# Will this change to a Trainium2 kernel pass its check?

The kernel runs 3 model parts in a row (ditl, mixerb, mamba370) on the 8 cores of one Trainium2 chip. It is written with Tile and Bass and kept as a source tree under src/, which a build step joins into one file. The check builds it, runs it in the instruction-level simulator with the race detector on, and compares the outputs with a reference. The source before the change passes.

## The change

~~~diff
--- a/src/schedule.py
+++ b/src/schedule.py
@@ -189,9 +189,10 @@
     scan.mix(ctx, 0)
     scan.weigh(ctx, 2)
     scan.weigh(ctx, 3)
+    warm.fill(ctx, 2)
     scan.mix(ctx, 1)
     mamba_proj.gate_silu(ctx, z)
-    warm.fill(ctx, 3)
+    warm.fill(ctx, 4)
     scan.finish(ctx, 0)
     scan.finish(ctx, 1)
     ditl_out.store(ctx)
~~~

## Review

The diff adds a call warm.fill(ctx, 2) between scan.weigh and scan.mix(ctx, 1) and raises the later fill from 3 to 4. Where is warm.fill defined, and which other lines of src/ call or mention warm?

~~~text
$ grep -rnE warm src
src/ditl/norm_mid.py:1:from src.common import norm, warm
src/ditl/norm_mid.py:9:    warm.fill(ctx, 3)
src/schedule.py:2:from src.common import arena, consts, fold, vectors, warm
src/schedule.py:46:    warm.fill(ctx, 20)
src/schedule.py:67:    warm.fill(ctx, 3)
src/schedule.py:91:    warm.fill(ctx, 10)
src/schedule.py:92:    begun = warm.fill(ctx, 1, sb("d.h2G1")[:, 0].rearrange("p k t -> p (k t)"))
src/schedule.py:132:            warm.fill(ctx, 5, h[:])
src/schedule.py:133:        begun = warm.fill(ctx, 1, hG[:, 0, 0])
src/schedule.py:145:            warm.fill(ctx, 4)
src/schedule.py:154:            warm.fill(ctx, 6, sb("m.part11")[:])
src/schedule.py:170:    warm.fill(ctx, 7, sb("s.nT")[:].rearrange("p k t -> p (k t)"))
src/schedule.py:194:    warm.fill(ctx, 3)
src/common/warm.py:3:    bank, ones = ctx.bank(BANK, name="warm"), ctx.sb("c.ones")
~~~

The grep showed src/common/warm.py line 3 taking a bank named warm, without the line of the definition, and listed the callers in src/schedule.py and src/ditl/norm_mid.py. What does warm.fill write, in which bank, and what does its count govern?

~~~text
$ cat -n src/common/warm.py | sed -n '1,40p'
1	BANK = 7
2	def fill(ctx, count, after=None, cols=512):
3	    bank, ones = ctx.bank(BANK, name="warm"), ctx.sb("c.ones")
4	    for i in range(count):
5	        rhs = ones[:, 0:cols] if after is None or i else after
6	        inst = ctx.nc.tensor.matmul(bank[:, 0 : rhs.shape[1]], ctx.sb("c.ident")[:], rhs, start=True, stop=True)
7	    return inst
~~~

warm.fill issues count tensor matmuls into bank 7 named warm, reading c.ident and, by default, 512 columns of c.ones; if after is given, the first matmul reads after instead (src/common/warm.py lines 1-7). What stands around the new call in src/schedule.py, and which tiles or banks do those neighbouring steps name?

~~~text
$ cat -n src/schedule.py | sed -n '140,215p'
140	            mamba_loads.weights(ctx)
141	            mamba_loads.out(ctx)
142	            down.down(ctx, LOW, ((0, 0), (0, 1)), (2, 3))
143	        else:
144	            low = ditl_out.total(ctx, LOW, 0)
145	            warm.fill(ctx, 4)
146	        channel.up(ctx, n)
147	        channel.quarter(ctx, n, banks)
148	        if n:
149	            ditl_out.finish(ctx, LOW, low)
150	            ditl_out.send(ctx)
151	        channel.down(ctx, n)
152	        if n:
153	            nc.scalar.preload_act_table_set("natural_log_exp_and_others")
154	            warm.fill(ctx, 6, sb("m.part11")[:])
155	        else:
156	            down.down(ctx, LOW, ((1, 0),), (2,))
157	            mamba_prep.skip(ctx, 6)
158	        x = channel.fold(ctx, n)
159	        if n == 0:
160	            xb = sb("m.xb")
161	            nc.scalar.copy(xb[:], x[:, 0:384])
162	    return x
163	def mamba(ctx, x):
164	    nc, sb, ex = ctx.nc, ctx.sb, ctx.exchange
165	    mamba_norm.normalize(ctx, x)
166	    mamba_norm.send(ctx)
167	    channel.fold_rows(ctx, 1, 2)
168	    ex.open({"y1": [sb("m.y1G")], "part0": [sb("s.partG0")], "part1": [sb("s.partG1")], "y2": [sb("s.y2G")]})
169	    mixer_out.send(ctx)
170	    warm.fill(ctx, 7, sb("s.nT")[:].rearrange("p k t -> p (k t)"))
171	    steps.start(ctx)
172	    nc.scalar.preload_act_table(ACT.Exp)
173	    mamba_proj.features(ctx, KEY)
174	    steps.run(ctx)
175	    mamba_proj.features(ctx, VAL)
176	    key = mamba_proj.conv(ctx, KEY)
177	    val = mamba_proj.conv(ctx, VAL)
178	    mamba_proj.silu(ctx, KEY, key)
179	    exponents = scan.exponents(ctx)
180	    mamba_proj.silu(ctx, VAL, val)
181	    steps.columns(ctx)
182	    scan.link(ctx)
183	    scan.scaled_values(ctx)
184	    for h in range(4):
185	        scan.fade(ctx, h, exponents)
186	    z = mamba_proj.gates(ctx)
187	    scan.weigh(ctx, 0)
188	    scan.weigh(ctx, 1)
189	    scan.mix(ctx, 0)
190	    scan.weigh(ctx, 2)
191	    scan.weigh(ctx, 3)
192	    scan.mix(ctx, 1)
193	    mamba_proj.gate_silu(ctx, z)
194	    warm.fill(ctx, 3)
195	    scan.finish(ctx, 0)
196	    scan.finish(ctx, 1)
197	    ditl_out.store(ctx)
198	    mixer_out.store(ctx)
199	    mamba_out.partial(ctx)
200	    mamba_out.finish(ctx)
201	    mamba_out.send(ctx)
202	    mamba_out.store(ctx)
~~~

The same lines leave open who else takes bank 7 and how ctx.bank allocates. Which lines of src/ define or call ctx.bank, and with which bank numbers?

~~~text
$ grep -rnE 'bank\(|BANK' src
src/ditl/down.py:13:    banks = [ctx.bank(b, name="down") for b in banks]
src/ditl/proj.py:4:    b, rows = ctx.bank(bank, name="own"), sb("d.rows")[:].rearrange("t (b j n) -> t j b n", j=2, n=128)
src/ditl/proj.py:14:        bank, b = ctx.bank(1 + c, name="o"), slice(2 * c, 2 * c + 2)
src/ditl/norm_in.py:33:    bank = ctx.bank(3 + k % 4, (P, 512), BF16, "xT")
src/ditl/mod.py:9:    b = ctx.bank(bank, name="modp")
src/ditl/mod.py:25:    b = ctx.bank(bank, (P, 2, 8), F32, "modc")
src/ditl/mod.py:34:    b = ctx.bank(bank, name="modr")
src/ditl/mod.py:44:        b, at = ctx.bank(bank, name="modr"), slice(512 * c, 512 * c + 512)
src/ditl/norm_mid.py:11:    banks = [ctx.bank(4 + half, (P, 2, P), BF16, "n2T") for half in range(2)]
src/ditl/up.py:15:    ctx.pipeline.run(f"ff_up{half}{tiles[0]}", steps, [ctx.bank(b, name="up") for b in banks], [h2, wup, vec], [(hid, len(steps))])
src/ditl/scores.py:2:S_BANKS = ((3, 4, 5, 6), (0, 1, 2, 3))
src/ditl/scores.py:3:T_BANKS = ((4, 5, 6, 0), (1, 2, 3, 4))
src/ditl/scores.py:7:        bank = ctx.bank(S_BANKS[h][m], name="s")
src/ditl/scores.py:15:        bank = ctx.bank(T_BANKS[h][n], name="sT")
src/ditl/attend.py:4:    av, recip = ctx.bank(5 + h, (P, 4, 65), F32, "av"), sb("d.recip")[:, h]
src/ditl/attend.py:12:    bank = ctx.bank(0, (P, 4, P), BF16, "mixT")
src/ditl/qkv.py:5:        self.q, self.k, self.v = ctx.bank(0, name="q"), ctx.bank(1, name="k"), ctx.bank(2, (P, 4, P), F32, "v")
src/ditl/out.py:10:    b = ctx.bank(bank, name="ff")
src/mixerb/channel.py:4:HT_BANK, UP_BANKS, DOWN_BANKS, FOLD_BANK = 4, (1, 2, 3), (4, 2), 1
src/mixerb/channel.py:16:    bank = ctx.bank(HT_BANK, (P, 6, P), BF16, "hT")
src/mixerb/channel.py:29:    banks = [ctx.bank(b, (P, P), name="up") for b in UP_BANKS]
src/mixerb/channel.py:47:    banks = [ctx.bank(b, name="dn") for b in DOWN_BANKS]
src/mixerb/channel.py:54:    bank = ctx.bank(FOLD_BANK, name="xx")
src/mixerb/channel.py:59:    out, cols = ctx.bank(bank, name="xr"), ctx.sb(f"m.partG{n}")[:].rearrange("p j (b n) -> p b j n", n=128)
src/mixerb/token.py:4:U_BANKS, X_BANKS = (0, 1, 2, 3, 4), (5, 6)
src/mixerb/token.py:14:    banks = [ctx.bank(b, name="tu") for b in U_BANKS]
src/mixerb/token.py:18:    banks = [ctx.bank(b, name="x") for b in X_BANKS]
src/mixerb/prep.py:17:    b = ctx.bank(bank, (P, 6), F32, "bup")
src/common/norm.py:8:    both = ctx.bank(bank, (P, 4), F32, "join")
src/common/warm.py:1:BANK = 7
src/common/warm.py:3:    bank, ones = ctx.bank(BANK, name="warm"), ctx.sb("c.ones")
src/common/arena.py:3:BANK = 2048
src/common/arena.py:41:    def bank(self, index, shape=(P, 512), dtype=F32, name="bank"):
src/common/arena.py:44:        return self.psum.tile(list(shape), dtype, name=tag, tag=tag, offset=index * BANK)
src/common/vectors.py:8:    b = ctx.bank(bank, (P, n), BF16, "vec")
src/common/context.py:10:    def bank(self, *args, **kwargs):
src/common/context.py:11:        return self.arena.bank(*args, **kwargs)
src/mamba370/proj.py:4:U_BANKS, CONV_BANKS, Z_BANK = {KEY: 1, VAL: 2}, {KEY: 3, VAL: 4}, 7
src/mamba370/proj.py:11:    b = ctx.bank(bank, (P, 2, 256), F32, "pair")
src/mamba370/proj.py:16:    ctx.nc.vector.tensor_copy(ctx.sb("s.u")[:, f : f + 2, 4:260], pair(ctx, U_BANKS[f], 128 * f)[:])
(57 lines in all)
~~~

Bank 7 is also Z_BANK in src/mamba370/proj.py line 4, and the new fill at src/schedule.py line 192 precedes gate_silu(ctx, z), line 194 of the changed file. The hazard is a bank 7 claim while z is unread: a refused order, a cycle of waits, or a stale read. Where do gates write z and gate_silu read it?

~~~text
$ cat -n src/mamba370/proj.py | sed -n '1,70p'
1	from src.common.types import ACT, F32, OP, P
2	from src.mamba370.config import GATE
3	VAL, KEY = 0, 2
4	U_BANKS, CONV_BANKS, Z_BANK = {KEY: 1, VAL: 2}, {KEY: 3, VAL: 4}, 7
5	def moving(ctx, k):
6	    return ctx.sb("s.nG")[:, :, k, :].rearrange("p r (a i) -> p a r i", a=2)
7	def multiply(ctx, out, weights):
8	    for k in range(6):
9	        ctx.nc.tensor.matmul(out, weights[:, k], moving(ctx, k), start=k == 0, stop=k == 5)
10	def pair(ctx, bank, at):
11	    b = ctx.bank(bank, (P, 2, 256), F32, "pair")
12	    for i in range(2):
13	        multiply(ctx, b[:, i], ctx.sb("s.w")[:, :, at + 128 * i : at + 128 * i + 128])
14	    return b
15	def features(ctx, f):
16	    ctx.nc.vector.tensor_copy(ctx.sb("s.u")[:, f : f + 2, 4:260], pair(ctx, U_BANKS[f], 128 * f)[:])
17	def conv(ctx, f):
18	    nc, bank = ctx.nc, ctx.bank(CONV_BANKS[f], (P, 2, 256), F32, "conv")
19	    for i in range(2):
20	        for j in range(4):
21	            nc.tensor.matmul(bank[:, i], ctx.sb("s.diag")[:, 4 * (f + i) + j], ctx.sb("s.u")[:, f + i, 1 + j : 257 + j], start=j == 0, stop=j == 3)
22	    nc.scalar.activation(ctx.sb("s.th")[:, f : f + 2], bank[:], ACT.Tanh)
23	    return bank
24	def silu(ctx, f, bank):
25	    ctx.nc.vector.scalar_tensor_tensor(ctx.sb("s.uT")[:, f : f + 2], ctx.sb("s.th")[:, f : f + 2], 1.0, bank[:], OP.add, OP.mult)
26	def gates(ctx):
27	    return pair(ctx, Z_BANK, GATE)
28	def gate_silu(ctx, bank):
29	    th = ctx.sb("s.th")[:, 4:6]
30	    ctx.nc.scalar.activation(th, bank[:], ACT.Tanh, scale=0.5)
31	    ctx.nc.vector.scalar_tensor_tensor(ctx.sb("s.gate")[:], th, 1.0, bank[:], OP.add, OP.mult)
~~~

The tile z sits in bank 7 as pair, and gate_silu reads it twice (src/mamba370/proj.py lines 30-31). The grep for banks showed ctx.bank served by src/common/arena.py lines 41-44 as psum.tile with tag and offset index*BANK. The src lines leave the rule for explicit offsets unstated. Which pages of docs/ describe what happens to an older tile when a newer one claims the same bytes, and what a later read of the older tile does?

~~~text
$ grep -rnE 'overlap|explicit offset|offset=|released|stale|deadlock' docs
(library or docs, not printed)
~~~

The grep pointed to docs/trainium-docs/programming-models/02-tile.md line 29, which names offset= and refers to a section on tile offsets; it did not give the rule. Which lines of 02-tile.md carry that section?

~~~text
$ grep -rnE '[Oo]ffset' docs/trainium-docs/programming-models/02-tile.md
(library or docs, not printed)
~~~

Line 48 of 02-tile.md says that the first write of a tile with an offset waits for the last use of tiles written earlier on those bytes; it does not show two-engine cycles. What do weigh, mix and finish put on which engine, and where are they defined?

~~~text
$ grep -rnE . src/mamba370/scan.py
1:from src.common.types import ACT, BF16, F32, OP, P
2:RUN_BANKS, LINK_BANK, V_BANK, MIX_BANKS = (0, 5, 6, 1), 3, 4, (2, 3)
3:def exponents(ctx):
4:    nc, sb = ctx.nc, ctx.sb
5:    run, neg, minus = sb("s.runT"), sb("s.neg"), sb("s.minus")
6:    banks = [ctx.bank(b, (P, 384), F32, "runb") for b in RUN_BANKS]
7:    for at, src, masked in ((slice(0, 256), slice(0, 256), slice(0, 128)), (slice(256, 384), slice(128, 256), slice(256, 384))):
8:        for h, bank in enumerate(banks):
9:            row = slice(32 * h, 32 * h + 1)
10:            nc.tensor.matmul(bank[:, at], minus[row, :], run[row, src], start=True, stop=False)
11:        for bank in banks:
12:            nc.tensor.matmul(bank[:, masked], sb("c.ident")[:], neg[:], start=False, stop=True)
13:    return banks
14:def fade(ctx, h, banks):
15:    for a, at in ((0, slice(0, 256)), (1, slice(256, 384))):
16:        ctx.nc.scalar.activation(ctx.sb("s.fade")[:, h, at], banks[h][:, at], ACT.Exp, bias=ctx.sb("s.col")[:, a, 4 + h : 5 + h])
17:def link(ctx):
18:    nc, sb = ctx.nc, ctx.sb
19:    put, get = sb("s.uT")[:, 2], sb("s.uT")[:, 3]
20:    bank = ctx.bank(LINK_BANK, (P, 384), F32, "link")
21:    nc.tensor.matmul(bank[:, 0:256], put[:, 0:128], get, start=True, stop=True)
22:    nc.tensor.matmul(bank[:, 256:384], put[:, 128:256], get[:, 128:256], start=True, stop=True)
23:    nc.vector.tensor_copy(sb("s.link")[:], bank[:])
24:def scaled_values(ctx):
25:    nc, sb = ctx.nc, ctx.sb
26:    bank = ctx.bank(V_BANK, (P, 2, 256), BF16, "vT")
27:    for a in range(2):
28:        for f in range(2):
29:            nc.tensor.transpose(bank[:, a, 128 * f : 128 * f + 128], sb("s.uT")[:, f, 128 * a : 128 * a + 128], sb("c.ident")[:])
30:    split = lambda ap: ap.rearrange("p t (h e) -> p t h e", e=64)
31:    nc.vector.tensor_tensor(split(sb("s.vd")[:]), split(bank[:]), sb("s.col")[:, :, 0:4].unsqueeze(3).to_broadcast([P, 2, 4, 64]), OP.mult)
32:def weigh(ctx, h):
33:    fade = ctx.sb("s.fade")[:, h]
34:    ctx.nc.vector.tensor_tensor(fade, fade, ctx.sb("s.link")[:], OP.mult)
35:def mix(ctx, f):
36:    nc, sb = ctx.nc, ctx.sb
37:    fades, vd = sb("s.fade"), sb("s.vd")
38:    bank = ctx.bank(MIX_BANKS[f], (P, 256), F32, "mix")
39:    for q in range(2):
40:        h, e = 2 * f + q, slice(64 * q, 64 * q + 64)
(48 lines in all)
~~~

The grep output shows weigh as one vector operation (src/mamba370/scan.py lines 32-34) and stops inside mix at line 40. What do lines 35-48 show of the instructions in mix after its matmuls and of finish, in particular any read of s.gate or of a mix bank?

~~~text
$ cat -n src/mamba370/scan.py | sed -n '35,48p'
35	def mix(ctx, f):
36	    nc, sb = ctx.nc, ctx.sb
37	    fades, vd = sb("s.fade"), sb("s.vd")
38	    bank = ctx.bank(MIX_BANKS[f], (P, 256), F32, "mix")
39	    for q in range(2):
40	        h, e = 2 * f + q, slice(64 * q, 64 * q + 64)
41	        src = slice(64 * h, 64 * h + 64)
42	        nc.tensor.matmul(bank[e, :], vd[:, 0, src], fades[:, h, 0:256], start=True, stop=False)
43	        nc.tensor.matmul(bank[e, 128:256], vd[:, 1, src], fades[:, h, 256:384], start=False, stop=True)
44	    nc.vector.scalar_tensor_tensor(sb("s.mix")[:, f], sb("s.uT")[:, f], sb("s.skip")[:, f : f + 1], bank[:], OP.mult, OP.add)
45	def finish(ctx, f):
46	    nc, sb = ctx.nc, ctx.sb
47	    nc.vector.scalar_tensor_tensor(sb("s.gm")[:, f], sb("s.gate")[:, f], 0.5, sb("s.mix")[:, f], OP.mult, OP.mult)
48	    nc.scalar.activation(sb("s.gm2")[:, f], sb("s.gm")[:, f], ACT.Square)
~~~

Mix ends with a vector operation that reads the bank its tensor matmuls wrote (src/mamba370/scan.py lines 42-44). If both engines keep program order, fill waits on gate_silu, behind mix(1) on vector, whose matmuls stand behind fill. Where does src/ set the scheduling mode or reorder instructions?

~~~text
$ grep -rnE 'schedul|TileContext|priority|reorder|tc\.' src
src/main.py:1:from src import schedule
src/main.py:3:    return schedule.shard_spec()
src/main.py:5:    schedule.run(tc, ins, outs)
src/schedule.py:20:        stack.enter_context(tc.manual_schedule(engines={ENG.PE, ENG.Activation, ENG.DVE, ENG.Pool, ENG.SP}))
src/common/arena.py:46:    sbuf = stack.enter_context(tc.tile_pool(name="arena", bufs=1))
src/common/arena.py:47:    psum = stack.enter_context(tc.tile_pool(name="banks", bufs=1, space=PSUM))
src/common/stream.py:5:        self.tc, self.nc, self.turn, self.ids = tc, tc.nc, 0, {}
src/common/stream.py:6:        self.ring = [tc.alloc_semaphore(f"stream{i}") for i in range(RING)]
src/common/stream.py:16:        with self.tc.tile_critical(name=f"burst{self.turn}", done=done) as section:
src/common/stream.py:21:            self.tc.add_manual_dep(section, hold.ins.name, info, reason="hold the stream")
src/common/order.py:5:    ctx.tc.add_manual_dep(inst.ins, earlier.ins.name, info, reason="order")
src/common/exchange.py:10:        self.block = self.tc.collective(replica_groups=GROUP, shared_outs=outs, sems=len(channels))
src/common/context.py:6:        self.tc, self.nc, self.ins, self.outs, self.arena = tc, tc.nc, ins, outs, arena
src/common/pipeline.py:4:        self.tc, self.nc = tc, tc.nc
src/common/pipeline.py:5:        self.filled = tc.alloc_semaphore("pipe_pe")
src/common/pipeline.py:6:        self.emptied = {ENG.Activation: tc.alloc_semaphore("pipe_act"), ENG.DVE: tc.alloc_semaphore("pipe_dve")}
src/common/pipeline.py:17:        with self.tc.tile_critical(name=name, done=done):
~~~

Line 20 of src/schedule.py opens tc.manual_schedule for PE, Activation, DVE, Pool and SP. Which lines of 02-tile.md define manual_schedule, and what do they say of the order that an engine keeps and of an instruction stuck at its head?

~~~text
$ grep -rnE 'manual_schedule|program order|Deadlock' docs/trainium-docs/programming-models/02-tile.md
(library or docs, not printed)
~~~

Lines 184 and 206 of 02-tile.md say listed engines issue in written order, and that the compile stops with a deadlock where the pool slot wanted by one instruction is freed by nothing but a later one of its own engine; this case spans engines. Does the region opened at src/schedule.py line 20 cover the call of mamba?

~~~text
$ cat -n src/schedule.py | sed -n '1,60p'
1	from contextlib import ExitStack
2	from src.common import arena, consts, fold, vectors, warm
3	from src.common.context import Ctx
4	from src.common.types import ACT, ENG
5	from src.ditl.config import HIGH, LOW
6	from src.mamba370.proj import KEY, VAL
7	from src.ditl import attend, config as ditl_config, down, loads as ditl_loads, mod, norm_in, norm_mid, out as ditl_out, plan as ditl_plan, proj, qkv, scores, up
8	from src.mamba370 import config as mamba_config, loads as mamba_loads, norm_in as mamba_norm, out as mamba_out, plan as mamba_plan
9	from src.mamba370 import prep as mamba_prep, proj as mamba_proj, scan, steps
10	from src.mixerb import channel, config as mixer_config, gather, loads as mixer_loads, out as mixer_out, plan as mixer_plan, prep as mixer_prep, token
11	STAGES = ["start", "d.norm", "d.qkv", "d.attn", "d.proj", "d.ffn", "d.out", "m.tok0", "m.ch0", "m.tok1", "m.ch1", "s.proj", "s.scan", "s.out"]
12	def shard_spec():
13	    return {**ditl_config.SPEC, **mixer_config.SPEC, **mamba_config.SPEC}
14	def run(tc, ins, outs):
15	    with ExitStack() as stack:
16	        sbuf, psum = arena.open_pools(stack, tc)
17	        last = STAGES[-1]
18	        regions = consts.regions(last) + fold.regions(last) + ditl_plan.regions() + mixer_plan.regions() + mamba_plan.regions()
19	        ctx = Ctx(tc, ins, outs, arena.Arena(sbuf, psum, regions, STAGES))
20	        stack.enter_context(tc.manual_schedule(engines={ENG.PE, ENG.Activation, ENG.DVE, ENG.Pool, ENG.SP}))
21	        ditl_start(ctx)
22	        ditl_attention(ctx)
23	        ditl_feed_forward(ctx)
24	        mamba(ctx, mixer(ctx))
25	        ctx.exchange.close()
26	def ditl_start(ctx):
27	    nc, sb, ex = ctx.nc, ctx.sb, ctx.exchange
28	    ctx.stream.pid(nc.vector)
29	    ditl_loads.first(ctx)
30	    nc.scalar.preload_act_table(ACT.Exp)
31	    consts.build(ctx)
32	    mamba_prep.constants(ctx)
33	    fold.build(ctx)
34	    mod.silu(ctx)
35	    ex.open({
36	        "mod0": [sb("d.modg0")], "mod1": [sb("d.modg1")], "mix": [sb("d.mixG")], "h21": [sb("d.h2G1")], "h20": [sb("d.h2G0")],
37	        "part1": [sb("d.partG1")], "x0": [sb("m.xG0")], "h0": [sb("m.hG0")],
38	    })
39	    mod.partial(ctx, 0, 0, nc.scalar.copy)
40	    mod.gather(ctx, 0)
41	    ex.arrive("mod0")
42	    ditl_loads.proj(ctx)
43	    ditl_loads.up(ctx)
44	    ctx.stream.burst(mamba_loads.small(ctx) + mixer_loads.small(ctx, 0) + mixer_loads.small(ctx, 1))
45	    mixer_loads.up(ctx, 0)
46	    warm.fill(ctx, 20)
47	    norm_in.stats(ctx)
48	    norm_in.normalize(ctx)
49	    vectors.columns(ctx, "d.vec", 2)
50	    mod.bias(ctx)
51	    mod.columns(ctx, 1, sb("d.mod01"), 0)
52	    project = qkv.Project(ctx)
53	    for k in range(8):
54	        norm_in.transpose(ctx, k)
55	        if k > 2:
56	            project.add(k - 3)
57	    for k in range(5, 8):
58	        project.add(k)
59	    mod.partial(ctx, 1, 3, nc.scalar.copy)
60	    mod.partial(ctx, 2, 4, nc.scalar.copy)
~~~

Lines 19-25 of src/schedule.py show mamba running inside the manual region, with PE, Activation and DVE listed. With bank 7 held until the read of z by gate_silu, does the check end in a cycle of waits?

## Verdict

1. The change puts warm.fill(ctx, 2) ahead of scan.mix(ctx, 1) and gate_silu(ctx, z), and raises the later fill from 3 to 4. The fill claims bank 7 and writes it with nc.tensor matmuls (src/common/warm.py lines 1-6). z lies in the same bank (Z_BANK, src/mamba370/proj.py lines 4 and 27).
2. Before, the fill at src/schedule.py line 194 followed gate_silu at line 193, so both reads of z (proj.py lines 30-31) stood ahead of it, and its wait could be met.
3. Now the fill's first write still waits for the last use of z (02-tile.md line 48). This closes a data race and a stale read of z. The last read on the vector engine is proj.py line 31.
4. That operation stands behind the vector operation of mix(1), scan.py line 44, which reads the bank written by the tensor matmuls of lines 42-43. Those matmuls stand behind the fill.
5. The manual schedule at src/schedule.py line 20 covers mamba and lists PE and DVE, so both keep written order (02-tile.md line 184). The cycle is fill, gate_silu, vector part of mix(1), matmuls of mix(1), fill.
6. The fourth matmul of the later fill adds no tile. The weightiest risk is this cycle, and it fires, likely during scheduling.

Forecast: deadlock.

## The check

~~~text
tile_stack_ditl_mixerb_mamba370.py: 44 modules, 1400 lines
E   concourse.bass_interp.DeadlockException: Deadlock detected!
E   Tile warm128_1775 (needed by I-1776, InstMatmult from src/common/warm.py:6) is waiting for a slot of tag 'warm128' (without tag= or offset=, a tile's tag is its name) of pool 'banks' (bufs=1); live tiles on the bytes of that tag's free slots: pair126_1751.
E   If tiles on the same bytes must be live at the same time, give one of them other bytes, for example with offset= or a larger ring window.
Core 0 deadlocked waiting for tile slot warm128_1775 (space=PSUM, bytes=262144, tag=Some("warm128_banks_98")) in I-1776
(cores stuck: [0]; every core's waits and its program are in check.log)
1 failed
~~~

## Finding the cause

The check ended in a scheduler deadlock: warm128 at src/common/warm.py line 6 waits for bytes held by pair126, the tile z. A cure keeps the early fill but in a bank free then. Which banks do the files of src/mamba370 claim?

~~~text
$ grep -rnE 'bank\(|BANKS? ?[,=]|pair\(ctx|_BANK' src/mamba370
src/mamba370/proj.py:4:U_BANKS, CONV_BANKS, Z_BANK = {KEY: 1, VAL: 2}, {KEY: 3, VAL: 4}, 7
src/mamba370/proj.py:10:def pair(ctx, bank, at):
src/mamba370/proj.py:11:    b = ctx.bank(bank, (P, 2, 256), F32, "pair")
src/mamba370/proj.py:16:    ctx.nc.vector.tensor_copy(ctx.sb("s.u")[:, f : f + 2, 4:260], pair(ctx, U_BANKS[f], 128 * f)[:])
src/mamba370/proj.py:18:    nc, bank = ctx.nc, ctx.bank(CONV_BANKS[f], (P, 2, 256), F32, "conv")
src/mamba370/proj.py:27:    return pair(ctx, Z_BANK, GATE)
src/mamba370/norm_in.py:11:    total = ctx.bank(3, (P, 1), F32, "ms")
src/mamba370/norm_in.py:16:    turned = ctx.bank(4, (P, 3, P), BF16, "nT")
src/mamba370/steps.py:3:DT_BANK, COL_BANK = 0, 2
src/mamba370/steps.py:7:    bank = ctx.bank(DT_BANK, (P, 256), F32, "dt")
src/mamba370/steps.py:21:    bank = ctx.bank(COL_BANK, (P, 2, 8), F32, "col")
src/mamba370/scan.py:2:RUN_BANKS, LINK_BANK, V_BANK, MIX_BANKS = (0, 5, 6, 1), 3, 4, (2, 3)
src/mamba370/scan.py:6:    banks = [ctx.bank(b, (P, 384), F32, "runb") for b in RUN_BANKS]
src/mamba370/scan.py:20:    bank = ctx.bank(LINK_BANK, (P, 384), F32, "link")
src/mamba370/scan.py:26:    bank = ctx.bank(V_BANK, (P, 2, 256), BF16, "vT")
src/mamba370/scan.py:38:    bank = ctx.bank(MIX_BANKS[f], (P, 256), F32, "mix")
src/mamba370/out.py:4:SS_BANK, OUT_BANKS, Y_BANK, SS2_BANK = 1, (4, 5, 6, 0), 2, 3
src/mamba370/out.py:12:            bank, at = ctx.bank(OUT_BANKS[2 * a + c], name="o"), AT[a] + 512 * c
src/mamba370/out.py:26:    part, ss = sb("s.part"), ctx.bank(SS_BANK, (P, 2), F32, "ss")
src/mamba370/out.py:35:    bank, ss = ctx.bank(Y_BANK, name="y2"), ctx.bank(SS2_BANK, (P, 2), F32, "ss2")
src/mamba370/prep.py:33:    b = ctx.bank(bank, (P, 2), F32, "skip")
~~~

Bank 0 has a runb tile that fade(ctx, 0) reads at src/mamba370/scan.py line 16, ahead of mix(0), and its next listed claim is in OUT_BANKS of src/mamba370/out.py line 4. Does the early fill in bank 0 let the check pass?

The message names warm128, first written by the matmul at src/common/warm.py line 6, waiting for bytes held by pair126, the z tile in bank 7 (src/mamba370/proj.py lines 4 and 27). The added warm.fill(ctx, 2) before scan.mix(ctx, 1) claims bank 7 while gate_silu, whose vector operation at proj.py line 31 reads z last, comes later. PE in manual order holds the matmuls of mix(1) behind that fill; the vector operation at scan.py line 44 needs those matmuls and stands ahead of the one at proj.py line 31. The cycle closes. Bank 0 is free there: its runb tile is read by fade(ctx, 0), whose result weigh(ctx, 0) and mix(ctx, 0) need before the fill.

~~~diff
--- a/src/common/warm.py
+++ b/src/common/warm.py
@@ -1,6 +1,6 @@
 BANK = 7
-def fill(ctx, count, after=None, cols=512):
-    bank, ones = ctx.bank(BANK, name="warm"), ctx.sb("c.ones")
+def fill(ctx, count, after=None, cols=512, index=BANK):
+    bank, ones = ctx.bank(index, name="warm"), ctx.sb("c.ones")
     for i in range(count):
         rhs = ones[:, 0:cols] if after is None or i else after
         inst = ctx.nc.tensor.matmul(bank[:, 0 : rhs.shape[1]], ctx.sb("c.ident")[:], rhs, start=True, stop=True)
--- a/src/schedule.py
+++ b/src/schedule.py
@@ -189,7 +189,7 @@
     scan.mix(ctx, 0)
     scan.weigh(ctx, 2)
     scan.weigh(ctx, 3)
-    warm.fill(ctx, 2)
+    warm.fill(ctx, 2, index=scan.RUN_BANKS[0])
     scan.mix(ctx, 1)
     mamba_proj.gate_silu(ctx, z)
     warm.fill(ctx, 4)
~~~

The build likely schedules the kernel without a deadlock, because the early fill waits for fade(ctx, 0), which stands ahead of it through mix(ctx, 0). The later fill of 4 stays in bank 7 behind gate_silu. The outputs likely match the reference, and the check likely passes.

~~~text
tile_stack_ditl_mixerb_mamba370.py: 44 modules, 1400 lines
Relative error of output 0 in the simulator: 2.566e-03
Relative error of output 1 in the simulator: 4.796e-03
Relative error of output 2 in the simulator: 6.541e-03
1 passed
~~~

The fix was run again with one part left out at a time (lines of the changed kernel):
- src/common/warm.py:2: needed; without it: E   TypeError: common_warm__fill() got an unexpected keyword argument 'index'
- src/schedule.py:192: needed; without it: E   concourse.bass_interp.DeadlockException: Deadlock detected!

## Why

The added warm.fill(ctx, 2) claims bank 7, where gates had placed z (src/mamba370/proj.py line 27). The build stopped: warm128 (src/common/warm.py line 6) waited for bytes of pair126, the tile z. The last read of z (proj.py line 31) is a vector operation written after src/mamba370/scan.py line 44, which reads what the matmuls of mix(1) write; these stand behind the fill. The region at src/schedule.py line 20 keeps PE and DVE in written order (02-tile.md line 184), which closes the cycle. With that fill in bank 0 the check passed; without the edit of src/schedule.py line 192 it deadlocked. The runs isolate the bank; the leg through mix(1) rests on the source.

In these runs, a bank 7 fill just ahead of mix(1) deadlocked; with none between gates and gate_silu, the kernel passed.

Read before the verdict: src/common/warm.py:1-40, src/schedule.py:140-215, src/mamba370/proj.py:1-70, src/mamba370/scan.py:35-48, src/schedule.py:1-60.
